# Will this change to a Trainium2 kernel pass its check?

The kernel runs 3 model parts in a row (internlm, longf, tinymoe) on the 8 cores of one Trainium2 chip. It is written with Tile and Bass and kept as a source tree under src/, which a build step joins into one file. The check builds it, runs it in the instruction-level simulator with the race detector on, and compares the outputs with a reference. The source before the change passes.

## The change

~~~diff
--- a/src/common/exchange.py
+++ b/src/common/exchange.py
@@ -7,7 +7,11 @@
         sem = self.handle.sems[self.used]
         self.used += 1
         got = self.handle.remote_dma_broadcast_einops(out, src, remote_sem=sem, **pattern)
-        self.handle.wait_inc(sem, got, acquire=[out])
+        if self.used <= 2:
+            for n in range(8):
+                self.handle.wait_inc(sem, got // 8, block_collective=True, acquire=[out] if n == 7 else [])
+        else:
+            self.handle.wait_inc(sem, got, acquire=[out])
     def gather(self, out, src, pattern, **sizes):
         self._send(out, src, repeat=pattern, sizes=sizes)
     def scatter(self, out, src, pattern, **sizes):
~~~

## Review

The change replaces one wait of the first two sends in src/common/exchange.py by eight waits of got // 8 with block_collective=True. What does the whole file look like around _send, and where do the semaphores of the handle come from?

~~~text
$ cat -n src/common/exchange.py | sed -n '1,60p'
1	from contextlib import contextmanager
2	from src.common.types import CHIP
3	class Exchange:
4	    def __init__(self, handle):
5	        self.handle, self.used = handle, 0
6	    def _send(self, out, src, **pattern):
7	        sem = self.handle.sems[self.used]
8	        self.used += 1
9	        got = self.handle.remote_dma_broadcast_einops(out, src, remote_sem=sem, **pattern)
10	        self.handle.wait_inc(sem, got, acquire=[out])
11	    def gather(self, out, src, pattern, **sizes):
12	        self._send(out, src, repeat=pattern, sizes=sizes)
13	    def scatter(self, out, src, pattern, **sizes):
14	        self._send(out, src, rearrange=pattern, sizes=sizes)
15	@contextmanager
16	def exchange(tc, outs, sends, stream=None):
17	    with tc.collective(replica_groups=CHIP, shared_outs=outs, sems=sends, stream=stream) as handle:
18	        yield Exchange(handle)
~~~

Lines 7 to 10 showed that each send takes its own semaphore sems[used], and line 17 that exchange passes its parameter sends to tc.collective as sems. Which lines of the libraries define wait_inc, block_collective and remote_dma_broadcast_einops?

~~~text
$ grep -rnE 'block_collective|def wait_inc|def remote_dma_broadcast_einops|def collective\b' lib/concourse
(library or docs, not printed)
~~~

Lines 6 to 18 of src/common/exchange.py did not show who opens an exchange or how many sends each has. Which lines of src/ open one, gather or scatter in it, or use wait_inc or block_collective directly?

~~~text
$ grep -rnE 'exchange|\.gather\(|\.scatter\(|wait_inc|block_collective|\.collective\(' src
src/tinymoe/output.py:13:    link.scatter(plan.parts[:], plan.part[:], "R t (S c) -> S t R c")
src/tinymoe/output.py:17:    link.gather(plan.y_all[:], plan.total[:], "R t c -> S t R c")
src/schedule.py:4:from src.common.exchange import exchange
src/schedule.py:37:        self.link = self.links.enter_context(exchange(self.k.tc, outs, sends, stream))
src/schedule.py:140:            lambda: (output3.partial(k, p, self.sums, rows), output3.scatter(self.link, p)),
src/schedule.py:141:            lambda: output3.gather(k, self.link, p),
src/internlm/output.py:10:    link.gather(plan.y_all[i][:], y[:], "R t c -> S t R c")
src/internlm/attention.py:34:    link.gather(plan.mix_all[i][:], mix[:], "R e g t -> S e R g t")
src/common/stream.py:21:                    self.marks.hold(self.tc, self.tc.active_crit_inst, mark, "loads beside no urgent exchange")
src/common/exchange.py:10:        self.handle.wait_inc(sem, got, acquire=[out])
src/common/exchange.py:16:def exchange(tc, outs, sends, stream=None):
src/common/exchange.py:17:    with tc.collective(replica_groups=CHIP, shared_outs=outs, sems=sends, stream=stream) as handle:
src/longf/near.py:58:    link.scatter(plan.near_parts[:], plan.near_part[:], "R t (S c) -> S t R c")
src/longf/near.py:61:    link.gather(plan.near_sum[:], plan.near_total[:], "R t c -> S t R c")
src/longf/own.py:24:    link.gather(plan.midT_all[:], plan.midT[:], "R p s t -> S p R s t")
src/longf/own.py:38:    link.scatter(plan.parts[:], plan.part[:].rearrange("p r s t -> p r (s t)"), "R p S c -> S p R c")
src/longf/own.py:46:    link.gather(plan.y_rows[:, :], plan.y[:], "R (h t) c -> S (R t) (h c)", h=2)
src/longf/attention.py:55:    link.gather(plan.near_mix_all[:], plan.near_mix[:], "R e t -> S e R t")
src/longf/attention.py:57:    link.scatter(plan.mix_all[:], plan.mix[:], "R e (S t) -> S e R t")
~~~

The grep in lib/ pointed, among other lines, to lines 746, 771, 802 and 806 of lib/concourse/tile.py. What does wait_inc emit with block_collective=True?

~~~text
$ cat -n lib/concourse/tile.py | sed -n '745,824p'
(library or docs, not printed)
~~~

The grep in src/ showed schedule.py opening the exchange at line 37. Which sends, outs and stream does it pass?

~~~text
$ cat -n src/schedule.py | sed -n '1,80p'
1	import re
2	from contextlib import ExitStack
3	from src import score
4	from src.common.exchange import exchange
5	from src.common.pe import keep_warm
6	from src.common.program import Program
7	from src.common.types import F32, P
8	from src.internlm import attention as attention1
9	from src.internlm import loads as loads1
10	from src.internlm import output as output1
11	from src.internlm import qkv as qkv1
12	from src.internlm import tokens as tokens1
13	from src.internlm.config import STEPS as STEPS1
14	from src.internlm.config import TILES as TILES1
15	from src.internlm.plan import Plan as Plan1
16	from src.longf import attention as attention2
17	from src.longf import loads as loads2
18	from src.longf import near, own
19	from src.longf import qkv as qkv2
20	from src.longf import tokens as tokens2
21	from src.longf.plan import Plan as Plan2
22	from src.tinymoe import experts as experts3
23	from src.tinymoe import loads as loads3
24	from src.tinymoe import output as output3
25	from src.tinymoe import tokens as tokens3
26	from src.tinymoe.plan import Plan as Plan3
27	QUARTER = STEPS1 // 4
28	class Schedule:
29	    def __init__(self, k):
30	        self.k, self.core, self.pool_core = k, k.nc.sync.partition_id(), k.nc.gpsimd.partition_id()
31	        self.one, self.two, self.three = Plan1(k), Plan2(k), Plan3(k)
32	        self.links = ExitStack()
33	        self.link = self.mark = None
34	        self.steps = self.internlm() | self.longf() | self.tinymoe()
35	    def connect(self, outs, sends, stream=None):
36	        self.links.close()
37	        self.link = self.links.enter_context(exchange(self.k.tc, outs, sends, stream))
38	    def play(self, words):
39	        for word in words.split():
40	            name, numbers, mark = re.fullmatch(r"([A-Za-z])(\d*)(?:@(\d+))?", word).groups()
41	            self.mark = mark and int(mark)
42	            self.steps[name](*map(int, numbers))
43	    def load(self, loads):
44	        self.k.stream.load(loads, self.mark)
45	    def begin(self):
46	        self.load(loads1.first_loads(self.k, self.one))
47	        self.connect([t[:] for t in self.one.mix_all[:-1] + self.one.y_all[:-1]], 2 * (TILES1 - 1))
48	    def internlm(self):
49	        k, p = self.k, self.one
50	        return {
51	            "I": lambda: self.load(loads1.output_loads(k, p)),
52	            "R": lambda i: tokens1.statistics(k, p, i, self.pool_core),
53	            "F": lambda i: tokens1.flip_tokens(k, p, i),
54	            "G": lambda c: tokens1.fold_gain(k, p, c),
55	            "J": lambda i, q: qkv1.project(k, p, i, range(q * QUARTER, (q + 1) * QUARTER)),
56	            "K": lambda i: qkv1.flip_heads(k, p, i),
57	            "S": lambda i: attention1.weigh(k, p, i),
58	            "T": lambda i: attention1.flip_weights(k, p, i),
59	            "V": lambda i: attention1.mix_values(k, self.link, p, i),
60	            "O": lambda i: output1.project_out(k, self.link, p, i),
61	            "U": lambda i: output1.store_output(k, p, i),
62	        }
63	    def longf(self):
64	        k, p = self.k, self.two
65	        def flip_tokens(j):
66	            tokens2.keep_rows(k, p, self.one, j)
67	            tokens2.flip_tokens(k, p, self.one, j)
68	        def near_links():
69	            last = (self.one.mix_all[-1], self.one.y_all[-1])
70	            self.connect([t[:] for t in (p.near_mix_all, p.near_parts, p.near_sum, *last)], 5, "near")
71	        def last_links():
72	            arrivals = (p.mix_all, p.midT_all, p.parts, self.three.parts, self.three.y_all)
73	            self.connect([t[:] for t in arrivals] + [p.y_rows[:, :]], 6, "last")
74	        group = attention2.near_group()
75	        tile = attention2.tile_group
76	        near_steps = (
77	            lambda: near.begin_projection(k, p, self.one),
78	            lambda: near.end_projection(k, p),
79	            lambda: near.flip_mid(k, p),
80	            lambda: near.lift(k, p),
~~~

The grep in lib/ pointed to tile.py line 952 for the send of the handle. What count does it return?

~~~text
$ cat -n lib/concourse/tile.py | sed -n '952,1031p'
(library or docs, not printed)
~~~

The lines of src/ read so far did not show the order in which the steps are played; schedule.py line 38 plays words. Which file of src/ holds these words?

~~~text
$ grep -rnE 'score|\.play\(' src
src/schedule.py:3:from src import score
src/schedule.py:158:        for words in (score.INTERNLM, score.CROSSING, score.LONGF, score.TINYMOE):
src/schedule.py:159:            s.play(words)
src/internlm/attention.py:7:def score(k, plan, i, g):
src/internlm/attention.py:9:    out = ring.take("score", [P, i + 1, P], F32)
src/internlm/attention.py:17:    scores = [score(k, plan, i, g)[:].rearrange("t j r -> t (j r)") for g in range(QUERIES)]
src/internlm/attention.py:20:    softmax(k.nc, flat, scores, SCALE, plan.small.take()[:])
src/common/program.py:21:        self.scores = Banks(self.arena, [4, 5])
src/common/softmax.py:2:def softmax(nc, weights, scores, scale, small):
src/common/softmax.py:4:    for n, score in enumerate(scores):
src/common/softmax.py:5:        nc.vector.reduce_max(low[:, n : n + 1], score, axis=FREE, negate=True)
src/common/softmax.py:7:    for n, score in enumerate(scores):
src/common/softmax.py:9:        nc.scalar.activation(weights[n], score, FN.Exp, bias=bias[:, one], scale=scale, accum_out=total[:, one])
src/common/softmax.py:11:    for n in range(len(scores)):
src/longf/attention.py:21:def score(k, plan, group, h):
src/longf/attention.py:23:    out = k.scores.take("score2", [group.count, width], F32)
src/longf/attention.py:33:    scores = [score(k, plan, group, h)[:] for h in range(HEADS)]
src/longf/attention.py:36:    softmax(k.nc, flat, scores, SCALE, plan.small.take()[: group.count])
~~~

tile.py line 1009 returns remote_sem_inc() of the trigger, and the words are in src/score.py. What order do the words give V and O?

~~~text
$ cat -n src/score.py | sed -n '1,60p'
1	INTERNLM = """
2	R0 F0 G0 R1 I G1 b r E0 J00 J01 F1 J02 J03 R2
3	q J10 J11 K0 J12 F2 S0 J13 R3
4	J20 T0 J21 K1 V0 J22 F3 S1 J23 R4 C
5	J30 T1 J31 K2 V1 J32 F4 S2 J33
6	J40 T2 J41 K3 V2 J42 S3 J43 y3 T3
7	K4 V3 O1 O2 O0 S4 O3
8	"""
9	CROSSING = """
10	X0 P0 H0 X1 P1 H1 Q0 N y2
11	"""
12	LONGF = """
13	X2 x1 U1@1 U2@1 U3@1 P2 H2 a0 n0 T4 a1 a2 V4 g0 g1
14	n1 x2 E1@2 O4 B M
15	n2 n3 n4 n5 g2 g3 n6 Q1 U4@3 U0@3 Y0@3 E2@3 y9
16	"""
17	TINYMOE = """
18	m0 w0 m1 L00 X3 L01 t0 m2 P3 L02 v0 w1 H3 L03 A0
19	t1 w2 L10 v1 L11 t2 w3 L12 v2 L13 A1 Y1 t3 v3 Y2 W o0
20	D0 L20 E3 Y3 L21 o1 L22 L23 D1 A2 E4 Y4 o2 D2
21	L3 A3 D3 L4 A4 u0 u1 u2 d0 d1 d2 d3 d4 d5 o3 D4 Z0 o4 Z1 Z2
22	"""
~~~

The score puts V0 and V1 first in the unnamed stream. The changed waits for parts of got may be met by increments of different senders. What do the docs say on such a semaphore race?

~~~text
$ grep -rnE '[Ss]emaphore race|race detector|partial count|different increments|remote_sem_inc|block_collective|ambiguous|intermediate' docs
(library or docs, not printed)
~~~

Which lines of the libraries implement or describe the detection of semaphore races?

~~~text
$ grep -rnE '[Ss]emaphore[ _]?[Rr]ace|[Rr]ace[ _]?[Dd]etector|detect_race|SemRace|sem_race|racy' lib/concourse
(library or docs, not printed)
~~~

The docs grep pointed to engines/05-dma-engines.md line 152 on counts short of the full one. What does the page say on a wait between two increments that arrive in any order?

~~~text
$ cat -n docs/trainium-docs/engines/05-dma-engines.md | sed -n '148,160p'
(library or docs, not printed)
~~~

05-dma-engines.md line 152 says, of the 16 counts that one DMA posts, that a value below 16 leaves open which of its bytes are there. The lib grep pointed to integration.py line 438 on a rejection by the detector. What does the detector reject there?

~~~text
$ cat -n lib/concourse/kernels/custom_comms/integration.py | sed -n '400,450p'
(library or docs, not printed)
~~~

What the detector does with a wait below the sum of unordered increments stays open; integration.py lines 436 to 439 speak only of the next signal on the semaphores of a barrier, which the detector rejects if a core may leave the section before its whole group has passed a hook. Which outcome does the check report for the eight executing waits on each of the first two slots?

## Verdict

1. The change turns the one unexecuted marker of the first two sends of each exchange into eight Pool waits on the same slot, each adding got // 8; the eighth carries acquire.
2. Before, one wait for the full count guarded out (exchange.py line 10). tile.py lines 746 to 750 say that block_collective=True makes each wait execute on Pool.
3. Deadlock: each send precedes its own waits in _send, and one score serves all cores (schedule.py lines 158 to 159). No peer is seen to need a later send, so this hazard is likely harmless.
4. Lost count: if got is not divisible by 8, the total falls short and the last acquire is early. The value of remote_sem_inc was not printed. With eight senders it is likely divisible, so this is open.
5. Data: only the eighth wait acquires out, at the full total if step 4 holds, so readers are likely still ordered.
6. Semaphore race: the sends of several cores raise one slot with no order among them. The first seven waits ask for part of the sum, which the increments of different senders can meet. The former full wait had one possible set of increments. No line read states the rule of the detector, so this is open; it weighs most and likely fires at the first executed partial wait, that of V0.

Forecast: semaphore race.

## The check

~~~text
tile_stack_internlm_longf_tinymoe.py: 36 modules, 1160 lines
E   concourse.bass_interp.WorkerRaceCondition: Worker process crashed during simulation: 1 (exit code 1), 2 (exit code 1), 4 (exit code 1), 6 (exit code 1), 7 (exit code 1)
E   Worker 1 raised bass_rust.SemaphoreRace: Pool (I-657) waits for semaphore $133 collective_0_88 >= 2, which can be met by core 0 (I-652) (incremented it to 2) and also by core 6 (I-652) (incremented it to 8): on hardware the wait may pass after either.
E   (The other workers' errors are in this exception's `raised`, and on stderr.)
1 failed
~~~

## Finding the cause

The patch below asks whether one executing Pool wait for the full got, with the same acquire, passes the check.

SemaphoreRace names Pool's wait I-657 for collective_0_88 >= 2, which core 0 (I-652) can meet with its increment to 2 and core 6 (I-652) with its increment to 8. A got // 8 of 2 fits that first target, if the slot starts at 0. In _send the cores broadcast to one semaphore of each receiver with no order among their increments. The loop added by the change, with wait_inc(sem, got // 8, block_collective=True, ...), makes Pool execute waits at partial totals, so whichever sender arrives first can release the first of them. Before the change exchange.py line 10 announced only the full got, and without block_collective the marker itself executed nothing. The loop of partial waits set the race off.

~~~diff
--- a/src/common/exchange.py
+++ b/src/common/exchange.py
@@ -8,8 +8,7 @@
         self.used += 1
         got = self.handle.remote_dma_broadcast_einops(out, src, remote_sem=sem, **pattern)
         if self.used <= 2:
-            for n in range(8):
-                self.handle.wait_inc(sem, got // 8, block_collective=True, acquire=[out] if n == 7 else [])
+            self.handle.wait_inc(sem, got, block_collective=True, acquire=[out])
         else:
             self.handle.wait_inc(sem, got, acquire=[out])
     def gather(self, out, src, pattern, **sizes):
~~~

The check likely passes: the executing wait of Pool on the first two slots asks for the full got, which needs the increments of all senders, so no partial count is waited for. Each wait follows its own send, so a deadlock is unlikely, and acquire still covers out.

~~~text
tile_stack_internlm_longf_tinymoe.py: 36 modules, 1159 lines
Relative error of output 0 in the simulator: 3.731e-03
Relative error of output 1 in the simulator: 7.224e-03
Relative error of output 2 in the simulator: 8.281e-03
1 passed
~~~

## Why

The changed _send in src/common/exchange.py gave each of the first two sends of an exchange eight executing waits for got // 8 on one semaphore, so the earlier ones asked for part of the sum. The run raised SemaphoreRace: Pool (I-657) waits for collective_0_88 >= 2, which core 0 (I-652), incrementing it to 2, and core 6 (I-652), incrementing it to 8, can each meet. The patch put one wait for the whole got in their place, still with block_collective=True and acquire=[out], and the check passed. Number and counts of the waits changed together, so the runs do not separate them. In these runs eight executing waits for got // 8 each on one semaphore failed, while one wait for the whole got per send held, executing or not.

Read before the verdict: src/common/exchange.py:1-60, lib/concourse/tile.py:745-824, src/schedule.py:1-80, lib/concourse/tile.py:952-1031, src/score.py:1-60, docs/trainium-docs/engines/05-dma-engines.md:148-160, lib/concourse/kernels/custom_comms/integration.py:400-450.
